# Will this change to a Trainium2 kernel pass its check?

The kernel runs 3 model parts in a row (eva02, sana, gemma270) on the 8 cores of one Trainium2 chip. It is written with Tile and Bass and kept as a source tree under src/, which a build step joins into one file. The check builds it, runs it in the instruction-level simulator with the race detector on, and compares the outputs with a reference. The source before the change passes.

## The change

~~~diff
--- a/src/eva02/layer.py
+++ b/src/eva02/layer.py
@@ -72,7 +72,7 @@
     rope.combine(m, L, "k", 1, 4, act)
     norm_in.turn_weight_parts(m, L, "v", 7, act)
     m.preload("Exp")
-def rest(m, L, cols, rows, with_half, beside_norm):
+def rest(m, L, cols, rows, with_half, beside_norm, at_end):
     clear_old(m, L)
     marks = project.project(m, L)
     project.moments(m, L, marks)
@@ -84,14 +84,16 @@
     L.zh_at, L.zhT_at = {}, {}
     hidden.normalize(m, L, 1)
     ffn.begin_down(m, rows, 2)
-    beside_norm()
+    back = beside_norm()
     warm.keep(m, 6, 3, L.half_at[1])
     hidden.turned(m, L, 1, cols, (4, 5, 6), (m.act, m.dve, m.act))
+    back()
     hidden.normalize(m, L, 0)
     own_turned = lambda half: half == 0 and hidden.turned(m, L, 0, cols, (7, 4, 5), (m.act, m.dve, m.act))
     marks = ffn.down(m, L, 1, 0, own_turned)
     part_at = pair.send_sums(m, "part", L.part_peer, L.part, C.SPANS, marks, 0)
     m.stream.hold("s_q0", part_at)
     marks = ffn.down(m, L, 0, 2)
+    at_end()
     L.y_at = pair.finish(m, L.x1, L.part_peer, part_at, L.y, C.SPANS, marks, 2, with_half)
 
--- a/src/eva02/project.py
+++ b/src/eva02/project.py
@@ -10,7 +10,6 @@
         a, b = half * 512, half * 512 + 512
         dense.begin(m, half, 512, rows.row("eva02_b_o", a, b), (0, m.const["eye"], L.own[:, a:b]))
     beside()
-    warm.keep(m, 6, 6)
 def project(m, L):
     marks = []
     views = [m.stream.use(f"e_o{i}") for i in range(3)]
--- a/src/gemma270/cache.py
+++ b/src/gemma270/cache.py
@@ -1,11 +1,13 @@
 from src.common import turn
 from src.gemma270 import config as C
 GROUPS = [(b, t, min(t + 4, C.TILES)) for b in range(C.SEQS) for t in range(0, C.TILES, 4)]
-def turn_keys(m, L, group, bank, lane):
+def turn_keys(m, L, group, bank):
     b, t0, t1 = GROUPS[group]
     sources = [L.k[:, b, t, f, :] for t in range(t0, t1) for f in range(2)]
     done = turn.blocks(m, bank, sources, [L.kv_at["k", b]])
     src = m.psum.half_words(bank, len(sources) * 128)
     dst = L.k[:, b, t0:t1, :, :].rearrange("p t f e -> p (t f e)")
-    L.keys_at = getattr(L, "keys_at", []) + [turn.out_plain(m, lane, dst, src, bank, done)]
+    def back(lane):
+        L.keys_at = getattr(L, "keys_at", []) + [turn.out_plain(m, lane, dst, src, bank, done)]
+    return back
 
--- a/src/sana/layer.py
+++ b/src/sana/layer.py
@@ -1,26 +1,31 @@
 from src.common import pair, warm
 from src.sana import config as C, ffn, mix, norm_in, project, qkv
-def to_norm(m, L, cols, rows, beside_norm, beside_state):
+def to_shares(m, L, cols, rows, beside_norm):
     L.m1.close(C.EPS)
-    qkv.begin(m, rows)
+    qkv.begin(m, rows, ("k", 2), ("v", 0))
     beside_norm()
-    warm.keep(m, 7, 2, L.m1.joined)
+    warm.keep(m, 3, 4)
     norm_in.turned(m, L, cols)
     m.dve.mark(m.nc.vector.memset(L.part, 0.0))
     qkv.keys(m, L, rows)
     qkv.values(m, L, rows)
     qkv.state(m, L)
-    got = mix.trade(m, L)
-    mix.total(m, L, got)
+    L.shares_at = mix.trade(m, L)
+def from_shares(m, L, cols, rows, beside_state, beside_norm):
+    mix.total(m, L, L.shares_at)
     qkv.queries(m, L, cols)
     beside_state()
-    warm.keep(m, 7, 6)
     project.begin(m, L, rows, 0, 1)
     mix.shares(m, L, lambda: project.begin(m, L, rows, 2))
     ffn.clear_old(m, L)
     project.project(m, L)
-def from_norm(m, L, cols, rows):
+    back = beside_norm()
+    warm.keep(m, 1, 3)
+    project.close(m, L)
+    warm.keep(m, 1, 2, L.m2.joined)
     project.turned(m, L, cols)
+    back()
+    m.stream.hold("s_down1", L.peer_at)
     ffn.up(m, L, cols)
     part_at = pair.send_sums(m, "s_part", L.part_peer, L.sent, C.SPANS, ffn.down(m, L, rows, 1, 4), 4)
     L.y_at = pair.finish(m, L.x1, L.part_peer, part_at, L.y, C.SPANS, ffn.down(m, L, rows, 0, 0), 0)
--- a/src/sana/project.py
+++ b/src/sana/project.py
@@ -1,5 +1,5 @@
 from concourse import mybir
-from src.common import dense, turn, warm
+from src.common import dense, turn
 from src.common.norm import Moments
 from src.sana import config as C
 OP = mybir.AluOpType
@@ -20,9 +20,8 @@
         m.act.wait(L.m2.piece(c, m.psum.bank(bank, C.CHUNK), done))
         L.x1_at.append(m.act.mark(m.nc.scalar.copy(L.x1[:, a:b], m.psum.bank(bank, C.CHUNK))))
         m.bank_free(L.x1_at[-1], bank)
-    warm.keep(m, 1, 4)
+def close(m, L):
     L.m2.close(C.EPS)
-    warm.keep(m, 1, 2, L.m2.joined)
 def turned(m, L, cols):
     m.act.wait(cols.ready)
     m.dve.wait(cols.ready, *L.x1_at)
--- a/src/sana/qkv.py
+++ b/src/sana/qkv.py
@@ -7,8 +7,8 @@
 OPEN = [("k", 0), ("k", 1), ("k", 2), ("v", 0)]
 def term(rows, n, c):
     return rows.row(f"sana_b_{n}", c * C.CHUNK, (c + 1) * C.CHUNK)
-def begin(m, rows):
-    for n, c in OPEN:
+def begin(m, rows, *which):
+    for n, c in which:
         dense.begin(m, BANKS[n] + c, C.CHUNK, term(rows, n, c))
 def chunk(m, L, rows, n, c):
     w = m.stream.use(f"s_{n}{c}")
--- a/src/schedule.py
+++ b/src/schedule.py
@@ -1,5 +1,5 @@
 from concourse import mybir
-from src.common import consts, order
+from src.common import consts, order, warm
 from src.common.arena import Shelf
 from src.common.exchange import Exchange
 from src.common.machine import Machine
@@ -8,7 +8,7 @@
 from src.eva02.plan import Plan as EvaPlan, loads as eva_loads
 from src.gemma270 import cache, layer as gemma, tables as gemma_tables
 from src.gemma270.plan import Plan as GemmaPlan, cols as gemma_cols, load_cache, loads as gemma_loads
-from src.sana import layer as sana, norm_in
+from src.sana import layer as sana, norm_in, qkv as sana_qkv
 from src.sana.plan import Plan as SanaPlan, loads as sana_loads
 EVA_COLS = [("eva02_g_m", 8), ("eva02_b_m", 8), ("eva02_g_hid", 11), ("eva02_b_hid", 11), ("eva02_b_q", 1), ("eva02_b_k", 1), ("eva02_b_v", 1)]
 SANA_COLS = [("sana_g_a", 9), ("sana_b_a", 9), ("sana_g_m", 9), ("sana_b_m", 9), ("sana_b_q", 9), ("sana_b_mup", 12)]
@@ -59,35 +59,40 @@
         load_cache(m, G, "k", E.early_free)
         load_cache(m, G, "v", [], [0])
         m.sp.wait(hello)
-        turn_keys = lambda groups, banks, lane=m.act: [cache.turn_keys(m, G, n, bank, lane) for n, bank in zip(groups, banks)]
-        project.trade(m, E, rows, lambda: turn_keys((0, 1, 2, 3), (2, 3, 4, 5), m.dve))
+        def turn_keys(groups, banks, *lanes):
+            back = [cache.turn_keys(m, G, n, bank) for n, bank in zip(groups, banks)]
+            return lambda: [write(lane) for write, lane in zip(back, lanes)]
+        project.trade(m, E, rows, lambda: turn_keys((0, 1), (2, 3), m.dve, m.act)())
+        scols.turn(4)
+        gcols.turn(5)
         m.sp.wait(E.recv_at)
         m.stream.issue(upto="e_down3")
-        scols.turn(3)
-        gcols.turn(4)
-        eva02.rest(m, E, cols, rows, lambda half, mark: norm_in.moments(m, S, half, mark), lambda: turn_keys([4], [7]))
+        with_half = lambda half, mark: norm_in.moments(m, S, half, mark)
+        at_end = lambda: (sana_qkv.begin(m, rows, ("k", 0), ("k", 1)), warm.keep(m, 6, 3))
+        eva02.rest(m, E, cols, rows, with_half, lambda: turn_keys([2], [7], m.act), at_end)
         load_cache(m, G, "v", [E.own_free], [1])
         m.stream.issue(upto="s_up0")
-    with m.section("sana"):
+    with m.section("sana_shares"):
         m.preload("Gelu_apprx_tanh")
         there = []
         def beside_norm():
             there.append(m.exchange.to_first("y0", y0_all, E.y, E.y_at))
-            turn_keys((5, 6), (6, 7))
-        def beside_state():
-            turn_keys((7, 8, 9), (4, 5, 3), m.dve)
-            gemma_tables.build(m, G, gcols)
-        sana.to_norm(m, S, scols, rows, beside_norm, beside_state)
-        m.stream.issue()
+            turn_keys((3, 4), (6, 7), m.act, m.act)()
+        sana.to_shares(m, S, scols, rows, beside_norm)
+        m.stream.issue(upto="s_up0")
     with tc.manual_schedule(engines={mybir.EngineType.SP}):
-        last_sections(m, E, S, G, scols, rows, outs, there, y0_all, y1_all)
-def last_sections(m, E, S, G, scols, rows, outs, there, y0_all, y1_all):
+        last_sections(m, E, S, G, scols, gcols, rows, turn_keys, outs, there, y0_all, y1_all)
+def last_sections(m, E, S, G, scols, gcols, rows, turn_keys, outs, there, y0_all, y1_all):
     nc, wait = m.nc, m.exchange
     with m.section("y0_there"):
         wait.await_at_first(there[0], y0_all)
+        wait.pass_after(wait.sent["shares"], y0_all)
     store(nc, m.pid, outs[0], y0_all, E.y)
-    with m.section("sana_ffn"):
-        sana.from_norm(m, S, scols, rows)
+    with m.section("sana_state"):
+        beside_state = lambda: gemma_tables.build(m, G, gcols)
+        sana.from_shares(m, S, scols, rows, beside_state, lambda: turn_keys([5], [7], m.act))
+        m.stream.issue()
+        turn_keys((6, 7, 8, 9), (3, 7, 4, 5), m.act, m.dve, m.act, m.dve)()
     with m.section("gemma270_scores"):
         m.preload("Exp")
         there.append(wait.to_first("y1", y1_all, S.y, S.y_at))
~~~

## Review

The change splits the sana section in two, moves key turns and bias openings, and adds pass_after on the shares semaphore. Which sections and issues does src/schedule.py set up before the change?

~~~text
$ cat -n src/schedule.py | sed -n '1,80p'
1	from concourse import mybir
2	from src.common import consts, order
3	from src.common.arena import Shelf
4	from src.common.exchange import Exchange
5	from src.common.machine import Machine
6	from src.common.stream import Stream
7	from src.eva02 import attend, layer as eva02, project, tokens
8	from src.eva02.plan import Plan as EvaPlan, loads as eva_loads
9	from src.gemma270 import cache, layer as gemma, tables as gemma_tables
10	from src.gemma270.plan import Plan as GemmaPlan, cols as gemma_cols, load_cache, loads as gemma_loads
11	from src.sana import layer as sana, norm_in
12	from src.sana.plan import Plan as SanaPlan, loads as sana_loads
13	EVA_COLS = [("eva02_g_m", 8), ("eva02_b_m", 8), ("eva02_g_hid", 11), ("eva02_b_hid", 11), ("eva02_b_q", 1), ("eva02_b_k", 1), ("eva02_b_v", 1)]
14	SANA_COLS = [("sana_g_a", 9), ("sana_b_a", 9), ("sana_g_m", 9), ("sana_b_m", 9), ("sana_b_q", 9), ("sana_b_mup", 12)]
15	ROWS = [("eva02_b_gate", 0, 0), ("sana_b_o", 0, 1344), ("eva02_b_up", 32, 0), ("sana_b_mdown", 32, 1344)]
16	ROWS += [("sana_b_k", 64, 0), ("sana_b_v", 64, 1152), ("eva02_b_o", 96, 0), ("eva02_b_down", 96, 1024)]
17	def store(nc, pid, out, sent, own, a=0, b=128):
18	    if a == 0:
19	        nc.sync.dma_start(out=order.blocks(out[:, :])[0], in_=own)
20	    target = out[:, :].rearrange("(p s) d -> p s d", s=8)
21	    source = sent.rearrange("(s p) d -> p s d", s=8)
22	    nc.sync.dma_start(out=target[a:b, 1:8], in_=source[a:b, 1:8], cond=pid == 0)
23	def program(tc, ins, outs):
24	    nc = tc.nc
25	    y0_all = nc.dram_tensor("y0_all", [1024, 1024], outs[0].dtype)[:, :]
26	    y1_all = nc.dram_tensor("y1_all", [1024, 1152], outs[0].dtype)[:, :]
27	    m = Machine(tc, ins)
28	    m.stream, m.exchange = Stream(m), Exchange(m)
29	    m.stream.plan(eva_loads(ins) + sana_loads(ins) + gemma_loads(ins))
30	    E = EvaPlan(m)
31	    S = SanaPlan(m, E.y)
32	    G = GemmaPlan(m, S.y)
33	    shelf = Shelf(m.sbuf, "c", "const")
34	    consts.place(m, shelf)
35	    cols = consts.Columns(m, shelf, "e", EVA_COLS)
36	    scols = consts.Columns(m, shelf, "s", SANA_COLS)
37	    gcols = consts.Columns(m, shelf, "g", gemma_cols())
38	    rows = consts.Rows(m, shelf, 2496)
39	    strided = consts.Strided(m, shelf, "eva02_g_a", "eva02_b_a")
40	    with m.section("eva02"):
41	        consts.load(m, m.act)
42	        tokens.load_all(m, E, lambda: strided.load(m.sp))
43	        consts.build(m)
44	        for x in (cols, scols, gcols):
45	            x.clear()
46	        cols.load(m.sp)
47	        eva02.begin(m, E)
48	        eva02.fill(m, E)
49	        rows.clear()
50	        eva02.projections(m, E, cols, strided)
51	        hello = m.exchange.hello(E.arm_at["k", 1])
52	        attend.run(m, E)
53	        m.preload("Silu")
54	        small = [lambda: rows.load(m.sp, ROWS), lambda: scols.load(m.sp), lambda: gcols.load(m.sp), lambda: tokens.load_own(m, E)]
55	        for load, upto in zip(small, ("e_gate0", "e_up0", "e_gate1", "e_up1")):
56	            m.stream.issue(upto=upto)
57	            load()
58	        m.stream.issue(upto="e_up2")
59	        load_cache(m, G, "k", E.early_free)
60	        load_cache(m, G, "v", [], [0])
61	        m.sp.wait(hello)
62	        turn_keys = lambda groups, banks, lane=m.act: [cache.turn_keys(m, G, n, bank, lane) for n, bank in zip(groups, banks)]
63	        project.trade(m, E, rows, lambda: turn_keys((0, 1, 2, 3), (2, 3, 4, 5), m.dve))
64	        m.sp.wait(E.recv_at)
65	        m.stream.issue(upto="e_down3")
66	        scols.turn(3)
67	        gcols.turn(4)
68	        eva02.rest(m, E, cols, rows, lambda half, mark: norm_in.moments(m, S, half, mark), lambda: turn_keys([4], [7]))
69	        load_cache(m, G, "v", [E.own_free], [1])
70	        m.stream.issue(upto="s_up0")
71	    with m.section("sana"):
72	        m.preload("Gelu_apprx_tanh")
73	        there = []
74	        def beside_norm():
75	            there.append(m.exchange.to_first("y0", y0_all, E.y, E.y_at))
76	            turn_keys((5, 6), (6, 7))
77	        def beside_state():
78	            turn_keys((7, 8, 9), (4, 5, 3), m.dve)
79	            gemma_tables.build(m, G, gcols)
80	        sana.to_norm(m, S, scols, rows, beside_norm, beside_state)
~~~

How does Machine in src/common/machine.py order waits, marks, sections and named tensors?

~~~text
$ cat -n src/common/machine.py | sed -n '1,77p'
1	from contextlib import contextmanager
2	from concourse import mybir
3	from src.common import arena
4	class Lane:
5	    def __init__(self, tc, engine, name):
6	        self.e = engine
7	        self.sem = tc.alloc_semaphore(f"{name}_count")
8	        self.n, self.seen, self.section = 0, {}, None
9	    def enter(self, section):
10	        self.n, self.section = 0, section
11	        self.seen = {k: v for k, v in self.seen.items() if k[1] is None}
12	    def mark(self, inst):
13	        inst.then_inc(self.sem, 1)
14	        self.n += 1
15	        return (self.sem, self.n, self.section)
16	    @property
17	    def so_far(self):
18	        return (self.sem, self.n, self.section)
19	    def wait(self, *marks):
20	        for m in marks:
21	            if isinstance(m, list):
22	                self.wait(*m)
23	            elif m is not None and m[2] in (None, self.section):
24	                sem, value, section = m
25	                key = (id(sem), section)
26	                if self.seen.get(key, 0) < value:
27	                    self.e.wait_ge(sem, value)
28	                    self.seen[key] = value
29	class Batch:
30	    def __init__(self, tc, name):
31	        self.sem = tc.alloc_semaphore(name)
32	        self.n = 0
33	    def add(self, lane, out, in_):
34	        lane.e.dma_start(out=out, in_=in_).then_inc(self.sem, 16)
35	        self.n += 16
36	    @property
37	    def all(self):
38	        return (self.sem, self.n, None)
39	class Machine:
40	    def __init__(self, tc, ins):
41	        nc = tc.nc
42	        self.tc, self.nc, self.ins = tc, nc, ins
43	        self.pe = Lane(tc, nc.tensor, "pe")
44	        self.act = Lane(tc, nc.scalar, "act")
45	        self.dve = Lane(tc, nc.vector, "dve")
46	        self.pool = Lane(tc, nc.gpsimd, "pool")
47	        self.sp = Lane(tc, nc.sync, "sp")
48	        self.lanes = (self.pe, self.act, self.dve, self.pool, self.sp)
49	        self.sbuf = arena.Sbuf(nc)
50	        self.psum = arena.Psum(nc)
51	        self.const = {}
52	        self.stream = None
53	        self.exchange = None
54	    @contextmanager
55	    def section(self, name):
56	        done = {}
57	        for lane in self.lanes:
58	            lane.enter(name)
59	        self.psum.free = [None] * 8
60	        before = {i.name for i in self.nc.all_instructions()}
61	        with self.tc.tile_critical(name=name, done=done):
62	            self.also, self.named = {}, []
63	            yield self
64	            body = [i for i in self.nc.all_instructions() if i.name not in before]
65	            mine = [*self.sbuf.touched(body), self.psum.t[:], *self.named]
66	            for lane in self.lanes[:4]:
67	                if lane.n:
68	                    done[(lane.sem, lane.n)] = mine
69	            for (sem, value, _), tensors in self.also.items():
70	                done[(sem, value)] = tensors
71	    def preload(self, function):
72	        self.nc.scalar.preload_act_table(getattr(mybir.ActivationFunctionType, function))
73	    def bank_wait(self, bank):
74	        self.pe.wait(self.psum.free[bank])
75	    def bank_free(self, mark, *banks):
76	        for b in banks:
77	            self.psum.free[b] = mark
~~~

What does src/sana/mix.py send under which name, and which banks and tiles do trade, total and shares read and write?

~~~text
$ cat -n src/sana/mix.py | sed -n '1,37p'
1	from concourse import mybir
2	from src.common import turn
3	from src.sana import config as C
4	OP = mybir.AluOpType
5	def trade(m, L):
6	    return m.exchange.spread("shares", L.shares, L.part, [L.part_at], rearrange="R p (S c) -> S p R c")
7	def total(m, L, got):
8	    m.dve.wait(got)
9	    with m.nc.allow_low_precision("the sum is fp32, the result is a matmul operand"):
10	        inst = m.nc.vector.tensor_reduce(L.total, L.shares.rearrange("p r c -> p c r"), mybir.AxisListType.X, OP.add)
11	    L.state_at = m.exchange.spread("state", L.state, L.total, [m.dve.mark(inst)], repeat="R p c -> S p (R c)")
12	    m.stream.hold("s_up1", L.state_at)
13	def shares(m, L, behind):
14	    v, t = m.nc.vector, m.nc.tensor
15	    m.pe.wait(L.state_at, L.qT_at)
16	    inst = [None] * 4
17	    for j in range(4):
18	        m.bank_wait(j)
19	    for g in range(C.GROUPS):
20	        for j in range(4):
21	            rows, at = slice(32 * j, 32 * j + 32), slice(g * C.WITH_SUM, (g + 1) * C.WITH_SUM)
22	            inst[j] = t.matmul(m.psum.bank(j)[:, at], L.qT[rows, g, :], L.state[rows, at], start=True, stop=True)
23	    done = [m.pe.mark(i) for i in inst]
24	    sums = m.psum.banks(0, 4)[:, :, 0 : C.STATE].rearrange("p j (g e) -> p j g e", e=C.WITH_SUM)
25	    m.dve.wait(*done)
26	    m.dve.wait(m.dve.mark(v.tensor_scalar(L.den, sums[:, :, :, C.HEAD], C.MIX_EPS, None, OP.add)))
27	    m.dve.wait(m.dve.mark(v.reciprocal(L.den, L.den)))
28	    out = L.mix.rearrange("p (g j e) -> p j g e", j=4, e=C.HEAD)
29	    L.mixT_at = []
30	    for bank, lane, a, b in ((4, m.act, 0, 4), (5, m.dve, 4, 9)):
31	        over = L.den[:, :, a:b].unsqueeze(3).to_broadcast([128, 4, b - a, C.HEAD])
32	        mark = m.dve.mark(v.tensor_tensor(out[:, :, a:b, :], sums[:, :, a:b, 0 : C.HEAD], over, OP.mult))
33	        turned = turn.blocks(m, bank, [L.mix[:, k * 128 : (k + 1) * 128] for k in range(a, b)], [mark])
34	        src = m.psum.half_words(bank, (b - a) * 128).rearrange("p (k t) -> p k t", t=128)
35	        L.mixT_at += [turn.out_plain(m, lane, L.mixT[:, a:b, :], src, bank, turned)] * (b - a)
36	    m.bank_free(mark, 0, 1, 2, 3)
37	    behind()
~~~

Lines 19 to 26 of src/common/machine.py skip marks of another section, and mix.py sets hold s_up1 in total, which now runs in sana_state. How do issue, use and hold in src/common/stream.py treat marks and order?

~~~text
$ cat -n src/common/stream.py | sed -n '1,59p'
1	from src.common import arena
2	from src.common.arena import BF16
3	def ktiles(w, a, b, rows=None):
4	    lo, hi = rows or (0, w.shape[0])
5	    return w[lo:hi, a:b].rearrange("(k p) n -> p k n", p=128)
6	class Load:
7	    def __init__(self, name, parts):
8	        self.name, self.parts = name, parts
9	        self.ready = self.freed = self.slot = None
10	        self.after = ()
11	class Stream:
12	    def __init__(self, m):
13	        self.m = m
14	        ring = m.sbuf.place("ring", [128, arena.SLOTS, arena.SLOT_BYTES // 2], BF16, "ring", 0)
15	        self.slots = [ring[:, i, :] for i in range(arena.SLOTS)]
16	        self.sems = [m.tc.alloc_semaphore(f"slot{i}") for i in range(arena.SLOTS)]
17	        self.level = [0] * arena.SLOTS
18	        self.loads, self.issued, self.by_name = [], 0, {}
19	    def plan(self, loads):
20	        for load in loads:
21	            i = len(self.loads)
22	            load.slot = i % arena.SLOTS
23	            self.level[load.slot] += 16 * len(load.parts)
24	            load.ready = (self.sems[load.slot], self.level[load.slot], None)
25	            self.loads.append(load)
26	            self.by_name[load.name] = load
27	    def view(self, load, part):
28	        at, shape, _ = load.parts[part]
29	        n = 1
30	        for d in shape[1:]:
31	            n *= d
32	        flat = self.slots[load.slot][0 : shape[0], at : at + n]
33	        return flat if len(shape) == 2 else flat.rearrange("p (a b) -> p a b", b=shape[2])
34	    def use(self, name, part=0):
35	        load = self.by_name[name]
36	        self.m.pe.wait(load.ready)
37	        return self.view(load, part)
38	    def use_all(self, name, n):
39	        load = self.by_name[name]
40	        self.m.pe.wait(load.ready)
41	        tiles = sum(shape[1] for _, shape, _ in load.parts)
42	        return self.slots[load.slot][:, 0 : tiles * n].rearrange("p (k n) -> p k n", n=n)
43	    def done(self, name, mark):
44	        self.by_name[name].freed = mark
45	    def hold(self, name, *marks):
46	        self.by_name[name].after = marks
47	    def issue(self, upto=None):
48	        lane = self.m.sp
49	        while self.issued < len(self.loads):
50	            i = self.issued
51	            load = self.loads[i]
52	            if i >= arena.SLOTS:
53	                lane.wait(self.loads[i - arena.SLOTS].freed)
54	            lane.wait(*load.after)
55	            for part, (_, _, source) in enumerate(load.parts):
56	                lane.e.dma_start(out=self.view(load, part), in_=source).then_inc(self.sems[load.slot], 16)
57	            self.issued += 1
58	            if load.name == upto:
59	                return
~~~

Which s_ stream tiles does src/sana/plan.py list?

~~~text
$ cat -n src/sana/plan.py | sed -n '1,46p'
1	from src.common.arena import BF16, FP32, Shelf, region_start
2	from src.common.stream import Load, ktiles
3	from src.sana import config as C
4	Y0_AT = 27904
5	class Plan:
6	    def __init__(self, m, y0):
7	        self.y0 = y0
8	        assert y0.tensor.manual_sbuf_range[0] == region_start("work") + Y0_AT
9	        w = Shelf(m.sbuf, "s", "work")
10	        self.z = w.put("z", [128, C.D], BF16)
11	        self.hT = w.put("hT", [128, C.KT, 128], BF16)
12	        self.x1 = w.put("x1", [128, C.D], FP32)
13	        self.mix = w.put("mix", [128, C.D], BF16)
14	        self.mixT = w.put("mixT", [128, C.KT, 128], BF16)
15	        self.part = w.put("part", [128, 8 * C.SHARE], FP32)
16	        self.total = w.put("total", [128, C.SHARE], BF16)
17	        self.den = w.put("den", [128, 4, C.GROUPS], FP32)
18	        self.shelf = w
19	        mark = w.at + 1024
20	        w2 = Shelf(m.sbuf, "s", "work", mark)
21	        self.k = w2.put("k", [128, C.D], BF16)
22	        self.v = w2.put("v", [128, C.HEADS, C.WITH_SUM], BF16)
23	        self.qT = w2.put("qT", [128, C.KT, 128], BF16)
24	        assert w2.at <= Y0_AT, w2.at
25	        w3 = Shelf(m.sbuf, "s", "work", mark)
26	        self.hidT = w3.put("hidT", [128, 2, C.HID_KT, 128], BF16)
27	        self.y = w3.put("y", [128, C.D], BF16)
28	        self.sent = w3.put("sent", [128, C.D], BF16)
29	        assert w3.at <= Y0_AT, w3.at
30	        self.hT_peer = m.exchange.box("s_hT_peer", [128, C.KT, 128], BF16)
31	        self.part_peer = m.exchange.box("s_part_peer", [128, C.D], BF16)
32	        self.shares = m.exchange.box("s_shares", [128, 8, C.SHARE], FP32)
33	        self.state = m.exchange.box("s_state", [128, 8 * C.SHARE], BF16)
34	def loads(ins):
35	    w = {k: ins["sana_w_" + k] for k in ("q", "k", "v", "o", "mup", "mdown")}
36	    out = []
37	    for n in "kvqo":
38	        for c in range(C.CHUNKS):
39	            out.append(Load(f"s_{n}{c}", [(0, [128, C.KT, C.CHUNK], ktiles(w[n], c * C.CHUNK, (c + 1) * C.CHUNK))]))
40	    for c, (a, b) in enumerate(C.UP):
41	        out.append(Load(f"s_up{c}", [(0, [128, C.KT, b - a], ktiles(w["mup"], a, b))]))
42	    for i in range(3):
43	        out.append(Load(f"s_down{i}", [(0, [128, 3, C.D], ktiles(w["mdown"][i * 384 : (i + 1) * 384, :], 0, C.D))]))
44	    tail = [(0, [128, 2, C.D], ktiles(w["mdown"][1152:1408, :], 0, C.D)), (2 * C.D, [128, 1, C.D], ktiles(w["mdown"][C.HID - 128 :, :], 0, C.D))]
45	    out.append(Load("s_down3", tail))
46	    return out
~~~

Where do the key tiles, the caches and the gemma weights lie in src/gemma270/plan.py?

~~~text
$ cat -n src/gemma270/plan.py | sed -n '1,68p'
1	import concourse.bass as bass
2	from src.common.arena import BF16, FP32, Shelf
3	from src.common.machine import Batch
4	from src.common.stream import Load, ktiles
5	from src.gemma270 import config as C
6	class Plan:
7	    def __init__(self, m, y1):
8	        self.y1 = y1
9	        s = m.sbuf
10	        self.k = s.place("g_k", [128, C.SEQS, C.TILES, 2, 128], BF16, "early", 0)
11	        self.v = s.place("g_v", [128, C.SEQS, C.TILES, 2, 128], BF16, "early", 17408)
12	        w = Shelf(s, "g", "work", 33792)
13	        self.one_plus = w.put("one_plus", [128, 20], FP32)
14	        self.gain = w.put("gain", [128, 5, 2], FP32)
15	        self.rot = w.put("rot", [128, 2, 5, 2], FP32)
16	        self.xT = w.put("xT", [128, C.KT, 2], FP32)
17	        self.sq = w.put("sq", [128, 80], FP32)
18	        self.rstd = w.put("rstd", [128, 5], FP32)
19	        self.diag = w.put("diag", [128, 6, 16], FP32)
20	        self.tmp = w.put("tmp", [128, 80], FP32)
21	        self.h = w.put("h", [128, C.KT, 2], BF16)
22	        self.xsq = w.put("xsq", [128, C.KT, 10], FP32)
23	        self.qkv = w.put("qkv", [128, 12, 2], FP32)
24	        self.a = w.put("a", [128, 5, 2, 2], FP32)
25	        self.b = w.put("b", [128, 5, 2, 2], FP32)
26	        self.q16 = w.put("q16", [128, 2, 2, 4], BF16)
27	        self.k16 = w.put("k16", [128, 2, 2], BF16)
28	        self.s = w.put("s", [128, 2, C.TILES + 1, 4], FP32)
29	        self.p = w.put("p", [128, 2, C.TILES + 1, 4], BF16)
30	        self.peak = w.put("peak", [128, 8], BF16)
31	        self.diag16 = w.put("diag16", [128, 8], BF16)
32	        self.top = w.put("top", [128, 8], FP32)
33	        self.sums = w.put("sums", [128, 8], FP32)
34	        self.fresh = w.put("fresh", [128, 2, 2, 4], FP32)
35	        self.mix = w.put("mix", [128, 8, 2], BF16)
36	        self.y = w.put("y", [128, C.KT, 2], FP32)
37	        self.xm = w.put("xm", [128, C.KT, 2], FP32)
38	        self.h2 = w.put("h2", [128, C.KT, C.TOKENS], BF16)
39	        self.gelu = w.put("gelu", [128, 2, C.TOKENS], FP32)
40	        self.hid = w.put("hid", [128, 2, C.TOKENS], BF16)
41	        self.part = w.put("part", [128, C.KT, C.TOKENS], FP32)
42	        self.fin = w.put("fin", [128, C.KT, C.TOKENS], FP32)
43	        self.xs = w.put("xs", [128, C.KT, C.TOKENS], FP32)
44	        self.xrow = w.put("xrow", [128, C.D], FP32)
45	        self.rows = w.put("rows", [128, C.D], BF16)
46	        self.all = m.exchange.box("g_all", [128, 8, C.KT, 2], FP32)
47	        self.parts = m.exchange.box("g_parts", [128, 8, C.KT * C.TOKENS], FP32)
48	def cols():
49	    n = lambda x: "gemma270_" + x
50	    return [(n("g_a"), 5), (n("g_a2"), 5), (n("g_m"), 5), (n("g_m2"), 5), (n("g_qn"), 2), (n("g_kn"), 2), (n("cos"), 1), (n("sin"), 1)]
51	def loads(ins):
52	    w = {k: ins["gemma270_w_" + k] for k in ("q", "k", "v", "o", "gate", "up", "down")}
53	    return [
54	        Load("g_q0", [(0, [128, 5, 640], ktiles(w["q"], 0, 640))]),
55	        Load("g_q1k", [(0, [128, 5, 384], ktiles(w["q"], 640, 1024)), (1920, [128, 5, 256], ktiles(w["k"], 0, 256))]),
56	        Load("g_vg", [(0, [128, 5, 256], ktiles(w["v"], 0, 256)), (1280, [128, 5, 256], ktiles(w["gate"], 0, 256))]),
57	        Load("g_o0", [(0, [128, 5, 640], ktiles(w["o"], 0, 640, (0, 640)))]),
58	        Load("g_o1d", [(0, [128, 3, 640], ktiles(w["o"], 0, 640, (640, 1024))), (1920, [128, 2, 640], ktiles(w["down"], 0, 640))]),
59	        Load("g_up", [(0, [128, 5, 256], ktiles(w["up"], 0, 256))]),
60	    ]
61	def load_cache(m, L, n, after, seqs=range(C.SEQS)):
62	    m.sp.wait(*after)
63	    L.kv_at = getattr(L, "kv_at", {})
64	    for b in seqs:
65	        batch = Batch(m.tc, f"cache_{n}{b}")
66	        src = m.ins[f"gemma270_{n}_past"][bass.ds(m.pid + 8 * b, 1), 0, :, :].squeeze(0)
67	        batch.add(m.sp, getattr(L, n)[:, b, :, :, :].rearrange("p t f e -> p t (f e)"), src.rearrange("(t p) e -> p t e", p=128))
68	        L.kv_at[n, b] = batch.all
~~~

Which eva02 loads does src/eva02/plan.py list?

~~~text
$ cat -n src/eva02/plan.py | sed -n '1,68p'
1	from src.common.arena import BF16, FP32, Shelf
2	from src.eva02 import config as C
3	from src.common.stream import Load, ktiles
4	class Plan:
5	    def __init__(self, m):
6	        s, place = m.sbuf, m.sbuf.place
7	        self.x = place("e_x", [128, 8, C.D], BF16, "early", 0)
8	        self.xT = place("e_xT", [128, C.KT, C.TOKENS], BF16, "early", 16384)
9	        w = Shelf(s, "e", "work")
10	        self.trigT = w.put("trigT", [128, 2, C.TOKENS], BF16)
11	        self.t = w.put("t", [128, 3, 2, 512], BF16)
12	        wg = w.put("wg", [128, 3, C.KT, 128], BF16)
13	        self.wg = {n: wg[:, i, :, :] for i, n in enumerate("qkv")}
14	        self.ax = w.put("ax", [128, C.TOKENS], BF16)
15	        self.aw = w.put("aw", [128, 3, 128], BF16)
16	        self.cw = w.put("cw", [128, 3, 128], BF16)
17	        self.bias = w.put("bias", [128, 3], FP32)
18	        self.arm = {"q": w.put("qa", [128, C.TOKENS], BF16), "k": w.put("ka", [128, C.TOKENS], BF16)}
19	        self.peaks = w.put("peaks", [128, C.TOKENS], BF16)
20	        self.spread = w.put("spread", [128, 8, 128], BF16)
21	        self.minus = w.put("minus", [128, 128], BF16)
22	        self.va = w.put("va", [128, 8, 2, 66], BF16)
23	        self.p = w.put("p", [128, 3, C.TOKENS], BF16)
24	        self.wide = self.p[:, 0, :].rearrange("p (t i d) -> p t i d", t=8, i=2)
25	        self.cx = self.p[:, 2, :].rearrange("p (t n) -> p t n", t=8)
26	        self.peak = w.put("peak", [128, 8, 2, 2], FP32)
27	        self.over = w.put("over", [128, 8, 2], FP32)
28	        self.mix = w.put("mix", [128, 8, 128], BF16)
29	        self.trig = w.put("trig", [128, 2, 8, 32], BF16)
30	        self.xstats = w.put("xstats", [128, 8, 2, 6], FP32)
31	        self.mv = w.put("mv", [128, 8, 2], FP32)
32	        self.rstd = w.put("rstd", [128, 8], FP32)
33	        self.std = w.put("std", [128, 8], FP32)
34	        assert w.at <= 40576, w.at
35	        self.mixT = place("e_mixT", [128, C.TOKENS], BF16, "work", 40576)
36	        self.own = place("e_own", [128, C.D], BF16, "early", 32768)
37	        self.recv = m.exchange.box("e_recv", [128, 8, 128], BF16)
38	        f = Shelf(s, "f", "work")
39	        self.x1 = f.put("x1", [128, C.D], FP32)
40	        self.z = f.put("z", [128, C.D], BF16)
41	        self.zT = [f.put("zT", [128, C.KT, 128], BF16), m.exchange.box("f_zT_peer", [128, C.KT, 128], BF16)]
42	        self.silu = f.put("silu", [128, 2, C.CHUNK], FP32)
43	        self.hid = f.put("hid", [128, 2, C.HID], FP32)
44	        self.zh = f.put("zh", [128, 2, C.HID], BF16)
45	        self.y = f.put("y", [128, C.D], BF16)
46	        self.zhT = f.put("zhT", [128, 2, C.HID_KT, 128], BF16)
47	        self.part = f.put("part", [128, C.D], BF16)
48	        self.stats = [f.put(f"stats{g}", [128, C.HID_CHUNKS, 6], FP32) for g in range(2)]
49	        self.half = f.put("half", [128, 2, 2], FP32)
50	        self.both = f.put("both", [128, 2, 4], FP32)
51	        self.theirs = f.put("theirs", [128, 2, 2], FP32)
52	        self.hrstd = f.put("hrstd", [128, 2], FP32)
53	        self.half_peer = [m.exchange.box(f"f_half_peer{g}", [128, 2], FP32) for g in range(2)]
54	        self.part_peer = m.exchange.box("f_part_peer", [128, C.D], BF16)
55	        self.ffn_shelf = f
56	def loads(ins):
57	    w = {k: ins["eva02_w_" + k] for k in ("q", "k", "v", "o", "gate", "up", "down")}
58	    out = [Load("e_qkv", [])]
59	    for i, (a, b) in enumerate(((0, 3), (3, 6), (6, 8))):
60	        out.append(Load(f"e_o{i}", [(0, [128, b - a, C.D], ktiles(w["o"][a * 128 : b * 128, :], 0, C.D))]))
61	    for c in range(C.HID_CHUNKS):
62	        for n in ("gate", "up"):
63	            out.append(Load(f"e_{n}{c}", [(0, [128, C.KT, C.CHUNK], ktiles(w[n], c * C.CHUNK, (c + 1) * C.CHUNK))]))
64	    for i in range(3):
65	        out.append(Load(f"e_down{i}", [(0, [128, 3, C.D], ktiles(w["down"][i * 384 : (i + 1) * 384, :], 0, C.D))]))
66	    tail = [(0, [128, 1, C.D], ktiles(w["down"][1152:1280, :], 0, C.D)), (C.D, [128, 1, C.D], ktiles(w["down"][C.HID - 128 :, :], 0, C.D))]
67	    out.append(Load("e_down3", tail))
68	    return out
~~~

src/common/stream.py lines 47 to 59 return only when the name just issued equals upto, and line 70 of src/schedule.py already stops at s_up0; a second stop there runs to the list's end. Which chunk counts fix the ring slots?

~~~text
$ grep -rnE '^(D|KT|CHUNKS?|UP|HID\w*|BANKS|SPANS|SEQS|TILES|OPEN|GROUPS|SHARE|WITH_SUM|FF|STATE|HEADS?|[A-Z_, ]+) = ' src
src/main.py:2:CORES = ("core_a", "core_b", "hbm")
src/sana/mix.py:4:OP = mybir.AluOpType
src/sana/config.py:1:D, HID, HEADS, HEAD = 1152, 2880 // 2, 36, 32
src/sana/config.py:2:EPS, MIX_EPS = 1e-5, 1e-6
src/sana/config.py:3:KT = D // 128
src/sana/config.py:4:CHUNK = 384
src/sana/config.py:5:CHUNKS = D // CHUNK
src/sana/config.py:6:SPANS = tuple((c * CHUNK, (c + 1) * CHUNK) for c in range(CHUNKS))
src/sana/config.py:7:UP = [(a, min(a + CHUNK, HID)) for a in range(0, HID, CHUNK)]
src/sana/config.py:8:HID_KT = -(-HID // 128)
src/sana/config.py:9:OLD = 128 * HID_KT - HID
src/sana/config.py:10:WITH_SUM = HEAD + 1
src/sana/config.py:11:GROUPS = HEADS // 4
src/sana/config.py:12:STATE = GROUPS * WITH_SUM
src/sana/config.py:13:SHARE = -(-STATE // 8)
src/sana/config.py:14:Y_WIDTH = 1024
src/sana/project.py:5:OP = mybir.AluOpType
src/sana/project.py:6:BANKS = (6, 7, 0)
src/sana/ffn.py:4:ACT = mybir.ActivationFunctionType
src/sana/qkv.py:4:ACT = mybir.ActivationFunctionType
src/sana/qkv.py:5:OP = mybir.AluOpType
src/sana/qkv.py:6:BANKS = {"k": 0, "v": 3}
src/sana/qkv.py:7:OPEN = [("k", 0), ("k", 1), ("k", 2), ("v", 0)]
src/schedule.py:13:EVA_COLS = [("eva02_g_m", 8), ("eva02_b_m", 8), ("eva02_g_hid", 11), ("eva02_b_hid", 11), ("eva02_b_q", 1), ("eva02_b_k", 1), ("eva02_b_v", 1)]
src/schedule.py:14:SANA_COLS = [("sana_g_a", 9), ("sana_b_a", 9), ("sana_g_m", 9), ("sana_b_m", 9), ("sana_b_q", 9), ("sana_b_mup", 12)]
src/schedule.py:15:ROWS = [("eva02_b_gate", 0, 0), ("sana_b_o", 0, 1344), ("eva02_b_up", 32, 0), ("sana_b_mdown", 32, 1344)]
src/schedule.py:30:    E = EvaPlan(m)
src/schedule.py:31:    S = SanaPlan(m, E.y)
src/schedule.py:32:    G = GemmaPlan(m, S.y)
src/common/turn.py:2:OP = mybir.AluOpType
src/common/turn.py:3:ACT = mybir.ActivationFunctionType
src/common/norm.py:3:OP = mybir.AluOpType
src/common/arena.py:3:WIDTH = {FP32: 4, BF16: 2}
src/common/arena.py:4:BASE, END = 16512, 228320
src/common/arena.py:5:SLOT_BYTES, SLOTS = 7168, 15
src/common/arena.py:6:REGIONS = {
src/common/order.py:1:LAST = slice(126, 128)
src/common/consts.py:5:OP = mybir.AluOpType
src/common/exchange.py:3:ARMS, CORES = 128, 8
src/common/exchange.py:4:ENGINES = 8
(99 lines in all)
~~~

Slot reuse follows from the load order in the plans. Which lines of src set freed through stream.done, and which call issue or hold?

~~~text
$ grep -rnE 'stream\.(done|issue|hold|use|use_all)\(|\.freed|\.issued' src
src/sana/mix.py:12:    m.stream.hold("s_up1", L.state_at)
src/sana/project.py:16:        w = m.stream.use(f"s_o{c}")
src/sana/project.py:19:        m.stream.done(f"s_o{c}", done)
src/sana/ffn.py:12:            w = m.stream.use(f"s_up{c}")
src/sana/ffn.py:20:                m.stream.done(f"s_up{c}", done)
src/sana/ffn.py:30:    views = [m.stream.use_all(f"s_down{i}", C.D) for i in range(4)]
src/sana/ffn.py:38:        m.stream.done(f"s_down{i}", marks[2])
src/sana/qkv.py:14:    w = m.stream.use(f"s_{n}{c}")
src/sana/qkv.py:17:    m.stream.done(f"s_{n}{c}", done)
src/sana/qkv.py:46:        w = m.stream.use(f"s_q{c}")
src/sana/qkv.py:48:        m.stream.done(f"s_q{c}", done)
src/schedule.py:56:            m.stream.issue(upto=upto)
src/schedule.py:58:        m.stream.issue(upto="e_up2")
src/schedule.py:65:        m.stream.issue(upto="e_down3")
src/schedule.py:70:        m.stream.issue(upto="s_up0")
src/schedule.py:81:        m.stream.issue()
src/common/stream.py:9:        self.ready = self.freed = self.slot = None
src/common/stream.py:18:        self.loads, self.issued, self.by_name = [], 0, {}
src/common/stream.py:44:        self.by_name[name].freed = mark
src/common/stream.py:49:        while self.issued < len(self.loads):
src/common/stream.py:50:            i = self.issued
src/common/stream.py:53:                lane.wait(self.loads[i - arena.SLOTS].freed)
src/common/stream.py:57:            self.issued += 1
src/gemma270/project.py:7:    w0, w1 = m.stream.use("g_o0"), m.stream.use("g_o1d", 0)
src/gemma270/ffn.py:24:    for bank, w in ((0, m.stream.use("g_vg", 1)), (6, m.stream.use("g_up"))):
src/gemma270/ffn.py:39:    w = m.stream.use("g_o1d", 1)
src/gemma270/qkv.py:18:    views = [m.stream.use("g_q0"), m.stream.use("g_q1k", 0), m.stream.use("g_q1k", 1), m.stream.use("g_vg", 0)]
src/eva02/tokens.py:7:    m.stream.issue(upto="e_qkv")
src/eva02/layer.py:94:    m.stream.hold("s_q0", part_at)
src/eva02/project.py:16:    views = [m.stream.use(f"e_o{i}") for i in range(3)]
src/eva02/project.py:21:        m.stream.done(f"e_o{i}", marks[1])
src/eva02/ffn.py:24:            w = m.stream.use(f"e_{name}{c}")
src/eva02/ffn.py:28:                m.stream.done(f"e_{name}{c}", marks[name])
src/eva02/ffn.py:47:    views = [m.stream.use_all(f"e_down{i}", C.D) for i in range(4)]
src/eva02/ffn.py:54:        m.stream.done(f"e_down{i}", marks[1])
src/eva02/attend.py:88:    m.stream.done("e_qkv", L.v_done)
~~~

The lists show s_q and s_o freed in src/sana/qkv.py line 48 and src/sana/project.py line 19, both now in sana_state. How many eva02 chunks precede the sana loads?

~~~text
$ cat -n src/eva02/config.py | sed -n '1,11p'
1	D, HIDDEN, HEADS, HEAD = 1024, 2688, 16, 64
2	TOKENS, CORES, OWN = 1024, 8, 128
3	EPS = 1e-6
4	KT = D // 128
5	HID = HIDDEN // 2
6	CHUNK = 448
7	HID_CHUNKS = HID // CHUNK
8	HID_KT = -(-HID // 128)
9	OLD = 128 * HID_KT - HID
10	SCORE_SCALE = 0.125
11	SPANS = ((0, 512), (512, 1024))
~~~

The load order puts s_k0 at index 14, s_q0 at 20 and g_q1k at 35, so g_q1k takes slot 5 after s_q0. What do begin, keys, values, state and queries read, in which banks, and when are the weights used?

~~~text
$ cat -n src/sana/qkv.py | sed -n '1,54p'
1	from concourse import mybir
2	from src.common import dense
3	from src.sana import config as C
4	ACT = mybir.ActivationFunctionType
5	OP = mybir.AluOpType
6	BANKS = {"k": 0, "v": 3}
7	OPEN = [("k", 0), ("k", 1), ("k", 2), ("v", 0)]
8	def term(rows, n, c):
9	    return rows.row(f"sana_b_{n}", c * C.CHUNK, (c + 1) * C.CHUNK)
10	def begin(m, rows):
11	    for n, c in OPEN:
12	        dense.begin(m, BANKS[n] + c, C.CHUNK, term(rows, n, c))
13	def chunk(m, L, rows, n, c):
14	    w = m.stream.use(f"s_{n}{c}")
15	    bias = None if (n, c) in OPEN else term(rows, n, c)
16	    done = dense.group(m, BANKS[n] + c, C.CHUNK, lambda k: L.hT[:, k, :], lambda k: w[:, k, :], range(C.KT), bias, lambda k: L.hT_at[k], first=bias is not None)
17	    m.stream.done(f"s_{n}{c}", done)
18	    return done
19	def keys(m, L, rows):
20	    for c in range(C.CHUNKS):
21	        m.act.wait(chunk(m, L, rows, "k", c))
22	        mark = m.act.mark(m.nc.scalar.activation(L.k[:, c * C.CHUNK : (c + 1) * C.CHUNK], m.psum.bank(c, C.CHUNK), ACT.Relu, bias=m.const["zero"][:, 0:1]))
23	        m.bank_free(mark, c)
24	    L.k_at = mark
25	def values(m, L, rows):
26	    m.dve.mark(m.nc.vector.memset(L.v[:, :, C.HEAD : C.WITH_SUM], 1.0))
27	    for c in range(C.CHUNKS):
28	        m.dve.wait(chunk(m, L, rows, "v", c))
29	        src = m.psum.bank(3 + c, C.CHUNK).rearrange("p (h e) -> p h e", e=C.HEAD)
30	        mark = m.dve.mark(m.nc.vector.tensor_copy(L.v[:, c * 12 : (c + 1) * 12, 0 : C.HEAD], src))
31	        m.bank_free(mark, 3 + c)
32	    L.v_at = mark
33	def state(m, L):
34	    m.pe.wait(L.k_at, L.v_at)
35	    m.bank_wait(6)
36	    for h in range(C.HEADS):
37	        g, j = divmod(h, 4)
38	        out = m.psum.bank(6)[32 * j : 32 * j + 32, g * C.WITH_SUM : (g + 1) * C.WITH_SUM]
39	        inst = m.nc.tensor.matmul(out, L.k[:, h * 32 : h * 32 + 32], L.v[:, h, :], start=True, stop=True)
40	    m.dve.wait(m.pe.mark(inst))
41	    L.part_at = m.dve.mark(m.nc.vector.tensor_copy(L.part[:, 0 : C.STATE], m.psum.bank(6, C.STATE)))
42	    m.bank_free(L.part_at, 6)
43	def queries(m, L, cols):
44	    L.qT_at = []
45	    for c in range(C.CHUNKS):
46	        w = m.stream.use(f"s_q{c}")
47	        done = dense.turned(m, c, lambda k, t: w[:, k, t * 128 : (t + 1) * 128], lambda k: L.hT[:, k, :], range(3), range(C.KT))
48	        m.stream.done(f"s_q{c}", done)
49	        m.act.wait(done, cols.ready)
50	        for t in range(3):
51	            src = m.psum.bank(c)[:, t * 128 : (t + 1) * 128]
52	            mark = m.act.mark(m.nc.scalar.activation(L.qT[:, c * 3 + t, :], src, ACT.Relu, bias=cols.col("sana_b_q", c * 3 + t), scale=1.0))
53	        m.bank_free(mark, c)
54	        L.qT_at.append(mark)
~~~

The split key turn leaves a bank read unmarked between its two halves, per the change. How do blocks and out_plain in src/common/turn.py wait for and free a bank?

~~~text
$ cat -n src/common/turn.py | sed -n '1,40p'
1	from concourse import mybir
2	OP = mybir.AluOpType
3	ACT = mybir.ActivationFunctionType
4	def blocks(m, bank, sources, after=()):
5	    m.pe.wait(m.const["eye_at"], *after)
6	    m.bank_wait(bank)
7	    out = m.psum.half_words(bank)
8	    for i, src in enumerate(sources):
9	        n = src.shape[1]
10	        inst = m.nc.tensor.transpose(out[0:n, i * 128 : i * 128 + src.shape[0]], src, m.const["eye"][0 : src.shape[0], 0 : src.shape[0]])
11	    return m.pe.mark(inst)
12	def out_scaled(m, lane, bank, pieces, after):
13	    lane.wait(after)
14	    marks = []
15	    for at, dst, scale, bias, *rows in pieces:
16	        src = m.psum.half_words(bank)[rows[0] if rows else slice(0, 128), at : at + dst.shape[1]]
17	        if lane is m.act:
18	            inst = m.nc.scalar.activation(dst, src, ACT.Identity, bias=bias, scale=scale)
19	        else:
20	            inst = m.nc.vector.tensor_scalar(dst, src, scale, bias, OP.mult, OP.add)
21	        marks.append(lane.mark(inst))
22	    m.bank_free(marks[-1], bank)
23	    return marks
24	def out_plain(m, lane, dst, src, bank, after):
25	    lane.wait(after)
26	    inst = m.nc.scalar.copy(dst, src) if lane is m.act else m.nc.vector.tensor_copy(dst, src)
27	    mark = lane.mark(inst)
28	    m.bank_free(mark, bank)
29	    return mark
30	def normalized(m, moments, x, z, out, pieces, scale, bias, again=()):
31	    marks, done = {}, []
32	    for ks, _, _ in pieces:
33	        cols = slice(ks[0] * 128, ks[-1] * 128 + 128)
34	        done.append(moments.rows(z[:, cols], x[:, cols]))
35	    for (ks, bank, lane), ready in zip(pieces, done):
36	        turned = blocks(m, bank, [z[:, k * 128 : (k + 1) * 128] for k in ks], [ready])
37	        places = [(i, k) for i, k in enumerate(ks)] + [(ks.index(b), k) for b, k in again if b in ks]
38	        got = out_scaled(m, lane, bank, [(i * 128, out[:, k, :], scale(k), bias(k)) for i, k in places], turned)
39	        marks |= {k: mark for (_, k), mark in zip(places, got)}
40	    return [marks[k] for k in sorted(marks)]
~~~

src/common/turn.py waits for the bank at line 6 and frees it at line 28. The weighed risk is the second stop at s_up0. Are the writes of ring slot 5 ordered, where g_q1k follows s_q0?

## Verdict

1. The change moves the queries and output projection into sana_state, and replaces issue() at src/schedule.py line 81 by issue(upto="s_up0") in sana_shares. Line 70, unchanged, already stops at s_up0.
2. src/common/stream.py lines 49 to 59 stop only after a load issued now bears that name. The second stop therefore never matches, and all remaining loads go out in sana_shares.
3. Ring indices: e_qkv 1 + e_o 3 + gate/up 6 + e_down 4 = 14 loads come before s_k0. With three loads each of k and v, s_q0 is 20; q 3, o 3, up 4, down 4 put g_q0 at 34 and g_q1k at 35. 35 - 15 = 20, so g_q1k reuses the slot of s_q0; g_vg and g_o0 reuse s_q1 and s_q2, g_o1d and g_up reuse s_o0 and s_o1.
4. Before, qkv.queries (line 48) and project (line 19) had set freed by then, so stream line 53 waited. Now freed is None and Lane.wait skips it. The last wait is s_v2.freed, which says nothing of s_q0.
5. The g_q1k DMA then writes slot 5 with the PE reads of s_q0 not ordered before it: a data race. PE's s_q0 wait could also count g_q1k increments.
6. The holds on s_up1 and s_down1 come too late. Banks: turn.py lines 6 and 28 guard each half, and bank 7 is retaken in eva02 after back(). The dense, pair and sana norm_in banks stayed unread and open.

Forecast: data race.

## The check

~~~text
tile_stack_eva02_sana_gemma270.py: 43 modules, 2023 lines
E   concourse.bass_interp.WorkerRaceCondition: Worker process crashed during simulation: 1 (exit code 1), 2 (exit code 1), 3 (exit code 1), 4 (exit code 1), 5 (exit code 1), 6 (exit code 1), 7 (exit code 1), 8 (exit code 1)
E   Worker 1 raised bass_rust.RaceCondition: Single-core race (core 0)
E   WRITE(timed_kernel/ring_94) without proper synchronization with prior op READ(timed_kernel/ring_94) which is PE instruction #1076, but this WRITE is only synchronized with PE instructions through #1039. The current op is SDMA packets on HWDGE queue of SP (qSPDynamicHW) engines 0,1,2,3,4,5,6,7,8,9,10,11,12,13,14,15 (#86 on engine 0).
E   Prior Instruction I-3497 :  PE Matmult wait:S[pe_count]>=142 out=[dt.float32@banks_set:[[4096, 128], [1, 128]]] in=[dt.bfloat16@timed_kernel/s_hT_142_set:[[1152, 128], [1, 128]], dt.bfloat16@timed_kernel/ring_94_set+17920:[[53760, 128], [1, 128]]] start_tensor_calc=True stop_tensor_calc=False tile_size=(128, 128) tile_position=(0, 0)  layer=timed_kernel
E   Current Instruction I-3460 :  SP DMACopy out=[dt.bfloat16@timed_kernel/ring_94_set+17920:[[53760, 128], [384, 5], [1, 384]]] in=[dt.bfloat16@gemma270_w_q_set+640:[[1024, 128], [131072, 5], [1, 384]]] queue=qSPDynamicHW mode=Copy oob_is_err=True cce_op=AluOpType.bypass single_packet=False ant_dge_precooked=True  update:S[slot5]+=16 layer=timed_kernel
E   Prior READ AP: PhysicalAccessPattern(ap=[[53760, 128], [1, 128]], offset=17920, dtype=dt.bfloat16, dynamic_ap_info=None, memref='timed_kernel/ring_94', memsetref='timed_kernel/ring_94_set', shape_register=None, bass_ap=None)
E   Current WRITE AP: PhysicalAccessPattern(ap=[[53760, 128], [384, 5], [1, 384]], offset=17920, dtype=dt.bfloat16, dynamic_ap_info=None, memref='timed_kernel/ring_94', memsetref='timed_kernel/ring_94_set', shape_register=None, bass_ap=None)
E   Shadow view of prior READ:1418
E   Shadow view of current WRITE:1532
E   Prior Instruction Traceback:
E     File "test_sim_stack_eva02_sana_gemma270.py", line 1161, in test_tile_stack_eva02_sana_gemma270
E       _rtest()
E     File "test_sim_stack_eva02_sana_gemma270.py", line 867, in test_tile_stack_eva02_sana_gemma270
E       _ret = tile_stack_eva02_sana_gemma270_kernel(tc, ins, outs)
E     File "src/main.py:12, in tile_stack_eva02_sana_gemma270_kernel
E       schedule__program(tc, ins, outs)
E     File "src/schedule.py:84, in schedule__program
E       schedule__last_sections(m, E, S, G, scols, gcols, rows, turn_keys, outs, there, y0_all, y1_all)
E     File "src/schedule.py:93, in schedule__last_sections
E       sana_layer__from_shares(m, S, scols, rows, beside_state, lambda: turn_keys([5], [7], m.act))
E     File "src/sana/layer.py:16, in sana_layer__from_shares
E       sana_qkv__queries(m, L, cols)
E     File "src/sana/qkv.py:47, in sana_qkv__queries
E       done = common_dense__turned(m, c, lambda k, t: w[:, k, t * 128 : (t + 1) * 128], lambda k: L.hT[:, k, :], range(3), range(sana_config__KT))
E     File "src/common/dense.py:26, in common_dense__turned
E       inst = m.nc.tensor.matmul(out, w, rhs(k), start=j == 0, stop=j == len(ks) - 1)
E   Current Instruction Traceback:
E     File "test_sim_stack_eva02_sana_gemma270.py", line 1161, in test_tile_stack_eva02_sana_gemma270
E       _rtest()
E     File "test_sim_stack_eva02_sana_gemma270.py", line 867, in test_tile_stack_eva02_sana_gemma270
E       _ret = tile_stack_eva02_sana_gemma270_kernel(tc, ins, outs)
E     File "src/main.py:12, in tile_stack_eva02_sana_gemma270_kernel
E       schedule__program(tc, ins, outs)
E     File "src/schedule.py:82, in schedule__program
E       m.stream.issue(upto="s_up0")
E     File "src/common/stream.py:56, in issue
E       lane.e.dma_start(out=self.view(load, part), in_=source).then_inc(self.sems[load.slot], 16)
E   caused by RuntimeError: in instruction I-3460: OpDebugInfo(OpDebugInfoData { op_name: None, tensorizer_id: None, filename: Some("tile_stack_eva02_sana_gemma270.py"), lineno: Some(269), bass_funcname: Some("common_stream__Stream.issue"), kernel_name: Some("test_tile_stack_eva02_sana_gemma270:timed_kernel"), 
E   (The other workers' errors are in this exception's `raised`, and on stderr.)
1 failed
~~~

## Finding the cause

The check names the PE read of ring offset 17920 from src/sana/qkv.py line 47 against the slot5 write issued at src/schedule.py line 82, as weighed. Which docs lines tell what a tile_critical section waits for before it starts?

~~~text
$ grep -rnE tile_critical docs/trainium-docs/programming-models/02-tile.md
(library or docs, not printed)
~~~

How do up and down in src/sana/ffn.py use the s_up and s_down loads that sana_state would now issue?

~~~text
$ cat -n src/sana/ffn.py | sed -n '1,39p'
1	from concourse import mybir
2	from src.common import dense
3	from src.sana import config as C
4	ACT = mybir.ActivationFunctionType
5	def clear_old(m, L):
6	    for g in range(2):
7	        m.dve.mark(m.nc.vector.memset(L.hidT[0 : C.OLD, g, C.HID_KT - 1, :], 0.0))
8	def up(m, L, cols):
9	    L.hidT_at = [[None] * C.HID_KT for _ in range(2)]
10	    for g, tokens in enumerate((L.hT, L.hT_peer)):
11	        for c, (a, b) in enumerate(C.UP):
12	            w = m.stream.use(f"s_up{c}")
13	            bank = (4 * g + c) % 4
14	            tiles = [slice(x, x + 128) for x in range(0, b - a - 127, 128)]
15	            if tiles[-1].stop < b - a:
16	                tiles.append(slice(b - a - 128, b - a))
17	            ready = lambda k: L.h2T_at[k] if g == 0 else L.peer_at
18	            done = dense.turned(m, bank, lambda k, t: w[:, k, t], lambda k: tokens[:, k, :], tiles, range(C.KT), ready)
19	            if g == 1:
20	                m.stream.done(f"s_up{c}", done)
21	            m.act.wait(done, cols.ready)
22	            for i in range(len(tiles)):
23	                k = a // 128 + i
24	                rows = slice(C.OLD if k == C.HID_KT - 1 else 0, 128)
25	                src = m.psum.bank(bank)[rows, i * 128 : (i + 1) * 128]
26	                bias = cols.col("sana_b_mup", k)[rows, :]
27	                L.hidT_at[g][k] = m.act.mark(m.nc.scalar.activation(L.hidT[rows, g, k, :], src, ACT.Gelu_apprx_tanh, bias=bias, scale=1.0))
28	            m.bank_free(L.hidT_at[g][k], bank)
29	def down(m, L, rows, g, base):
30	    views = [m.stream.use_all(f"s_down{i}", C.D) for i in range(4)]
31	    marks = []
32	    for c in range(3):
33	        cols = slice(c * C.CHUNK, (c + 1) * C.CHUNK)
34	        bias = rows.row("sana_b_mdown", c * C.CHUNK, (c + 1) * C.CHUNK) if g == 0 else None
35	        rhs = lambda k: views[k // 3][:, k % 3, cols]
36	        marks.append(dense.group(m, base + c, C.CHUNK, lambda k: L.hidT[:, g, k, :], rhs, range(C.HID_KT), bias, lambda k: L.hidT_at[g][k]))
37	    for i in range(4 if g == 0 else 0):
38	        m.stream.done(f"s_down{i}", marks[2])
39	    return marks
~~~

In src/common/pair.py, which banks do send_sums and finish use, and where are the banks freed?

~~~text
$ cat -n src/common/pair.py | sed -n '1,21p'
1	from concourse import mybir
2	OP = mybir.AluOpType
3	def send_sums(m, name, box, tile, spans, marks, base):
4	    sent = []
5	    for i, (a, b) in enumerate(spans):
6	        lane = (m.act, m.dve)[i % 2]
7	        lane.wait(marks[i])
8	        copy = m.nc.scalar.copy if lane is m.act else m.nc.vector.tensor_copy
9	        sent.append(lane.mark(copy(tile[:, a:b], m.psum.bank(base + i, b - a))))
10	        m.bank_free(sent[-1], base + i)
11	    return m.exchange.to_peer(name, box, tile, sent)
12	def finish(m, x, box, box_at, y, spans, marks, base, with_span=lambda i, mark: None):
13	    v, out = m.nc.vector, []
14	    m.dve.wait(box_at)
15	    m.dve.wait(m.dve.mark(v.tensor_tensor(x, x, box, OP.add)))
16	    for i, (a, b) in enumerate(spans):
17	        m.dve.wait(marks[i])
18	        out.append(m.dve.mark(v.tensor_tensor(y[:, a:b], m.psum.bank(base + i, b - a), x[:, a:b], OP.add)))
19	        m.bank_free(out[-1], base + i)
20	        with_span(i, out[-1])
21	    return out
~~~

How do begin and group in src/common/dense.py wait for a bank?

~~~text
$ cat -n src/common/dense.py | sed -n '1,27p'
1	def group(m, bank, cols, lhs, rhs, tiles, bias=None, ready=lambda k: None, first=True, last=True):
2	    t = m.nc.tensor
3	    out = m.psum.bank(bank, cols)
4	    if first:
5	        m.bank_wait(bank)
6	    for i, k in enumerate(tiles):
7	        m.pe.wait(ready(k))
8	        inst = t.matmul(out, lhs(k), rhs(k), start=first and i == 0, stop=last and bias is None and i == len(tiles) - 1, skip_group_check=not first)
9	    if bias is not None:
10	        hot, row = bias
11	        inst = t.matmul(out, hot, row, start=False, stop=last)
12	    return m.pe.mark(inst)
13	def begin(m, bank, cols, *terms):
14	    m.bank_wait(bank)
15	    (hot, row), *others = terms
16	    m.nc.tensor.matmul(m.psum.bank(bank, cols), hot, row, start=True, stop=False, skip_group_check=True)
17	    for at, lhs, rhs in others:
18	        m.nc.tensor.matmul(m.psum.bank(bank)[:, at : at + rhs.shape[1]], lhs, rhs, start=False, stop=False, skip_group_check=True)
19	def turned(m, bank, lhs, rhs, tiles, ks, ready=lambda k: None):
20	    m.bank_wait(bank)
21	    for i, tile in enumerate(tiles):
22	        for j, k in enumerate(ks):
23	            m.pe.wait(ready(k))
24	            w = lhs(k, tile)
25	            out = m.psum.bank(bank)[0 : w.shape[1], i * 128 : (i + 1) * 128]
26	            inst = m.nc.tensor.matmul(out, w, rhs(k), start=j == 0, stop=j == len(ks) - 1)
27	    return m.pe.mark(inst)
~~~

Does src/sana/project.py set peer_at, which the new hold on s_down1 names, and which banks do project and turned take?

~~~text
$ cat -n src/sana/project.py | sed -n '1,31p'
1	from concourse import mybir
2	from src.common import dense, turn
3	from src.common.norm import Moments
4	from src.sana import config as C
5	OP = mybir.AluOpType
6	BANKS = (6, 7, 0)
7	def begin(m, L, rows, *chunks):
8	    for c in chunks:
9	        a, b = c * C.CHUNK, (c + 1) * C.CHUNK
10	        spans = [(lo, hi) for lo, hi in ((a, min(b, C.Y_WIDTH)), (C.Y_WIDTH, b)) if lo < hi]
11	        y = [(lo - a, m.const["eye"], L.y0[:, lo % C.Y_WIDTH : lo % C.Y_WIDTH + hi - lo]) for lo, hi in spans]
12	        dense.begin(m, BANKS[c], C.CHUNK, rows.row("sana_b_o", a, b), *y)
13	def project(m, L):
14	    L.m2, L.x1_at = Moments(m, L.shelf, "s_m2", C.CHUNKS), []
15	    for c, bank in enumerate(BANKS):
16	        w = m.stream.use(f"s_o{c}")
17	        a, b = c * C.CHUNK, (c + 1) * C.CHUNK
18	        done = dense.group(m, bank, C.CHUNK, lambda k: L.mixT[:, k, :], lambda k: w[:, k, :], range(C.KT), None, lambda k: L.mixT_at[k], first=False)
19	        m.stream.done(f"s_o{c}", done)
20	        m.act.wait(L.m2.piece(c, m.psum.bank(bank, C.CHUNK), done))
21	        L.x1_at.append(m.act.mark(m.nc.scalar.copy(L.x1[:, a:b], m.psum.bank(bank, C.CHUNK))))
22	        m.bank_free(L.x1_at[-1], bank)
23	def close(m, L):
24	    L.m2.close(C.EPS)
25	def turned(m, L, cols):
26	    m.act.wait(cols.ready)
27	    m.dve.wait(cols.ready, *L.x1_at)
28	    pieces = [((0, 1, 2), 4, m.act), ((3, 4, 5), 5, m.dve), ((6, 7, 8), 6, m.act)]
29	    L.h2T_at = turn.normalized(m, L.m2, L.x1, L.z, L.hT, pieces, lambda k: cols.col("sana_g_m", k), lambda k: cols.col("sana_b_m", k))
30	    L.peer_at = m.exchange.to_peer("s_hT", L.hT_peer, L.hT, [L.h2T_at[5], L.h2T_at[8]])
~~~

Which bank does warm.keep in src/common/warm.py write, and does it wait for that bank?

~~~text
$ cat -n src/common/warm.py | sed -n '1,6p'
1	def keep(m, bank, count, *after):
2	    m.pe.wait(*after)
3	    m.bank_wait(bank)
4	    for _ in range(count):
5	        inst = m.nc.tensor.matmul(m.psum.bank(bank), m.const["hot"][:, 0, :], m.const["spare_row"], start=True, stop=True)
6	    m.bank_free(m.pe.mark(inst), bank)
~~~

Warm.keep writes its whole bank with start=True, and BANKS puts v0 in bank 3, which to_shares opens before warm.keep(m, 3, 4). What are hot and spare_row?

~~~text
$ grep -rnE 'spare_row|"hot"|warm\.keep|def row|def load|memset' src
src/sana/layer.py:7:    warm.keep(m, 3, 4)
src/sana/layer.py:9:    m.dve.mark(m.nc.vector.memset(L.part, 0.0))
src/sana/layer.py:23:    warm.keep(m, 1, 3)
src/sana/layer.py:25:    warm.keep(m, 1, 2, L.m2.joined)
src/sana/plan.py:34:def loads(ins):
src/sana/ffn.py:7:        m.dve.mark(m.nc.vector.memset(L.hidT[0 : C.OLD, g, C.HID_KT - 1, :], 0.0))
src/sana/qkv.py:26:    m.dve.mark(m.nc.vector.memset(L.v[:, :, C.HEAD : C.WITH_SUM], 1.0))
src/schedule.py:71:        at_end = lambda: (sana_qkv.begin(m, rows, ("k", 0), ("k", 1)), warm.keep(m, 6, 3))
src/common/norm.py:24:    def rows(self, out, in_):
src/common/warm.py:5:        inst = m.nc.tensor.matmul(m.psum.bank(bank), m.const["hot"][:, 0, :], m.const["spare_row"], start=True, stop=True)
src/common/consts.py:20:    c["hot"] = shelf.put("hot", [128, 4, 128], BF16)
src/common/consts.py:21:    c["spare_row"] = c["hot"].rearrange("p a b -> p (a b)")
src/common/consts.py:22:def load(m, lane):
src/common/consts.py:31:        c["ones_at"] = m.pool.mark(nc.gpsimd.memset(c[name], value))
src/common/consts.py:34:    hot = c["hot"]
src/common/consts.py:35:    m.dve.wait(m.dve.mark(nc.vector.memset(hot, 0.0)))
src/common/consts.py:37:        c["hot_at"] = m.dve.mark(nc.vector.memset(hot[32 * i : 32 * i + 1, i, :], 1.0))
src/common/consts.py:46:        self.zeroed = self.m.pool.mark(self.m.nc.gpsimd.memset(self.t, 0.0))
src/common/consts.py:47:    def load(self, lane, names):
src/common/consts.py:56:    def row(self, name, a, b):
src/common/consts.py:59:        return self.m.const["hot"][:, part // 32, :], self.t[:, col + a : col + b]
src/common/consts.py:71:        self.zeroed = self.m.pool.mark(self.m.nc.gpsimd.memset(self.raw, 0.0))
src/common/consts.py:72:    def load(self, lane):
src/common/consts.py:101:    def load(self, lane):
src/gemma270/plan.py:51:def loads(ins):
src/gemma270/plan.py:61:def load_cache(m, L, n, after, seqs=range(C.SEQS)):
src/build.py:158:def load(name):
src/eva02/tokens.py:4:def load_all(m, L, gains):
src/eva02/tokens.py:10:    def load(name, out, in_):
src/eva02/tokens.py:26:def load_own(m, L):
src/eva02/tokens.py:31:def load_trig(m, L, lane):
src/eva02/layer.py:6:    pool.mark(g.memset(L.cx, 0.0))
src/eva02/layer.py:7:    pool.mark(g.memset(L.cw, 0.0))
src/eva02/layer.py:8:    pool.mark(g.memset(L.minus, -1.0))
src/eva02/layer.py:9:    L.filled = pool.mark(g.memset(L.spread, 0.0))
src/eva02/layer.py:10:    L.va_ones = pool.mark(g.memset(L.va, 1.0))
src/eva02/layer.py:13:        m.dve.mark(m.nc.vector.memset(L.zhT[0 : C.OLD, g, C.HID_KT - 1, :], 0.0))
src/eva02/layer.py:23:    warm.keep(m, 7, 6, m.const["hot_at"])
src/eva02/layer.py:28:        warm.keep(m, 7, count)
src/eva02/layer.py:88:    warm.keep(m, 6, 3, L.half_at[1])
(42 lines in all)
~~~

Which banks does src/sana/norm_in.py take in turned, and does it touch bank 3?

~~~text
$ cat -n src/sana/norm_in.py | sed -n '1,15p'
1	from src.common import turn
2	from src.common.norm import Moments
3	from src.sana import config as C
4	def moments(m, L, half, after):
5	    if half == 0:
6	        L.m1 = Moments(m, L.shelf, "s_m1", 3)
7	        L.m1.piece(2, L.y0[:, 0:128], after)
8	    L.m1.piece(half, L.y0[:, half * 512 : half * 512 + 512], after)
9	def turned(m, L, cols):
10	    m.act.wait(cols.ready)
11	    m.dve.wait(cols.ready)
12	    pieces = [((0, 1, 2, 3), 4, m.act), ((4, 5, 6, 7), 5, m.dve)]
13	    L.hT_at = turn.normalized(
14	        m, L.m1, L.y0, L.z, L.hT, pieces, lambda k: cols.col("sana_g_a", k), lambda k: cols.col("sana_b_a", k), [(0, 8)]
15	    )
~~~

The docs grep pointed to lines 118 to 140 of the Tile page. What does a section with done wait for at its start?

~~~text
$ cat -n docs/trainium-docs/programming-models/02-tile.md | sed -n '116,165p'
(library or docs, not printed)
~~~

norm_in takes banks 4 and 5; warm.keep(m, 3, 4) erases the opened v0 bias in bank 3. Does the run pass without the second issue, and with warm.keep off bank 3?

The message names the SP write of g_q1k into ring offset 17920 (slot5), issued at src/schedule.py line 82, against the PE read in qkv.queries, line 47. The change's issue(upto="s_up0") follows an issue in the eva02 section that already stopped at s_up0, so Stream.issue never meets that name and sends every later load. g_q1k has index 35 and reuses the slot of index 20, s_q0, whose freed is still None because queries now run in sana_state; Lane.wait skips None. A second fault stands in to_shares: qkv.begin opens v0 in bank 3, then warm.keep(m, 3, 4) writes that bank with start=True, which drops the bias and leaves ones in 128 columns, and the v0 group continues with first=False.

~~~diff
--- a/src/sana/layer.py
+++ b/src/sana/layer.py
@@ -4,7 +4,7 @@
     L.m1.close(C.EPS)
     qkv.begin(m, rows, ("k", 2), ("v", 0))
     beside_norm()
-    warm.keep(m, 3, 4)
+    warm.keep(m, 5, 4)
     norm_in.turned(m, L, cols)
     m.dve.mark(m.nc.vector.memset(L.part, 0.0))
     qkv.keys(m, L, rows)
--- a/src/schedule.py
+++ b/src/schedule.py
@@ -79,7 +79,6 @@
             there.append(m.exchange.to_first("y0", y0_all, E.y, E.y_at))
             turn_keys((3, 4), (6, 7), m.act, m.act)()
         sana.to_shares(m, S, scols, rows, beside_norm)
-        m.stream.issue(upto="s_up0")
     with tc.manual_schedule(engines={mybir.EngineType.SP}):
         last_sections(m, E, S, G, scols, gcols, rows, turn_keys, outs, there, y0_all, y1_all)
 def last_sections(m, E, S, G, scols, gcols, rows, turn_keys, outs, there, y0_all, y1_all):
~~~

The kernel likely passes: the loads from s_up1 on go out in sana_state after queries and project set freed, with both holds in place, and v0 keeps its bias because the warming matmuls use bank 5, which norm_in retakes afterwards.

~~~text
tile_stack_eva02_sana_gemma270.py: 43 modules, 2022 lines
Relative error of output 0 in the simulator: 4.547e-03
Relative error of output 1 in the simulator: 4.138e-03
Relative error of output 2 in the simulator: 5.430e-03
1 passed
~~~

The fix was run again with one part left out at a time (lines of the changed kernel):
- src/sana/layer.py:7: needed; without it: E   AssertionError: relative error 8.878843e-01 > 2e-2 in output 1
- src/schedule.py:82: needed; without it: E   concourse.bass_interp.WorkerRaceCondition: Worker process crashed during simulation: 1 (exit code 1), 2 (exit code 1), 3 (exit code 1), 4 (exit code 1), 5 (exit code 1), 6 (exit code 1), 7 (exit c

## Why

In the changed src/schedule.py, the second `issue(upto="s_up0")` came after the eva02 section had already stopped at that load. `Stream.issue` therefore never met the name again and sent every remaining load. g_q1k reuses ring slot 5 of s_q0, whose `freed` was still None because `qkv.queries` had moved to sana_state, and `Lane.wait` skips None. The first run raised RaceCondition: the SP write updating slot5 against the PE read in src/sana/qkv.py line 47. Separately, `warm.keep(m, 3, 4)` overwrote bank 3 after v0 was opened there. With both cured the run passed; restoring either fault alone failed, the issue by WorkerRaceCondition, the warming by a relative error of 8.878843e-01 in output 1.

In these runs, g_q1k raced when issued before `stream.done` was called for s_q0, and held when issued after it.

Read before the verdict: src/schedule.py:1-80, src/common/machine.py:1-77, src/sana/mix.py:1-37, src/common/stream.py:1-59, src/sana/plan.py:1-46, src/gemma270/plan.py:1-68, src/eva02/plan.py:1-68, src/eva02/config.py:1-11, src/sana/qkv.py:1-54, src/common/turn.py:1-40.
